# Will this change to a Trainium2 kernel pass its check?

The kernel runs 3 model parts in a row (granite350, mixerl, yuan) on the 8 cores of one Trainium2 chip. It is written with Tile and Bass and kept as a source tree under src/, which a build step joins into one file. The check builds it, runs it in the instruction-level simulator with the race detector on, and compares the outputs with a reference. The source before the change passes.

## The change

~~~diff
--- a/src/common/consts.py
+++ b/src/common/consts.py
@@ -11,27 +11,23 @@
         self.half = region("half", [128, 1], F32, 4)
         self.zeros = region("zeros", [128, 256], BF, 2)
         self.raw = region("raw", [32, 128], BF, 2)
-        self.gains = region("gains", [128, 32], BF, 2)
+        self.gains = [region(f"gains{i}", [128, 16], BF, 2) for i in range(2)]
         self.cols = region("cols", [128, 64], F32, 4)
         self.gain_parts, self.row_parts = [], []
     def gain(self, src, order):
         i = len(self.gain_parts)
-        self.gain_parts.append((self.gains[:, 8 * i : 8 * i + 8], src.rearrange(order, p=128, k=8 if "h" not in order else 4)))
+        self.gain_parts.append((self.gains[i // 2][:, 8 * (i % 2) : 8 * (i % 2) + 8], src.rearrange(order, p=128, k=8 if "h" not in order else 4)))
         return self.cols[:, 8 * i : 8 * i + 8]
     def turned(self, src):
         at, n = sum(b - a for a, b, _ in self.row_parts), src.shape[0] // 128
         self.row_parts.append((at, at + n, src))
         return self.cols[:, 32 + at : 32 + at + n]
-    def load_gains(self, S, eng, sem, a, b):
+    def gain_loads(self, a, b):
         for dst, src in self.gain_parts[a:b]:
-            if len(src.shape) == 3:
-                dst = dst.rearrange("p (h k) -> p h k", h=2)
-            eng.dma_start(out=dst, in_=src).then_inc(sem, 16)
-        return sem, S.loading(sem, self.gains, 16 * (b - a))
-    def load_rows(self, S, eng, sem):
+            yield dst.rearrange("p (h k) -> p h k", h=2) if len(src.shape) == 3 else dst, src
+    def row_loads(self):
         for a, b, src in self.row_parts:
-            eng.dma_start(out=self.raw[a:b, :], in_=src.rearrange("(k p) -> k p", p=128)).then_inc(sem, 16)
-        return sem, S.loading(sem, self.raw, 16 * len(self.row_parts))
+            yield self.raw[a:b, :], src.rearrange("(k p) -> k p", p=128)
     def build(self, S, nc, pid):
         p, g, big = S.pool, nc.gpsimd, self.big
         p.settle(g.memset(self.ident[:], 0.0))
@@ -56,9 +52,9 @@
         n = self.row_parts[-1][1]
         out = bank.bitcast(BF)[:, 0:n]
         S.dve.wait(S.pe, S.pe.mark(nc.tensor.transpose(out, self.raw[0:n, :], self.ident[0:n, 0:n])))
-        nc.vector.tensor_copy(self.cols[:, 16:32], self.gains[:, 16:32])
+        nc.vector.tensor_copy(self.cols[:, 16:32], self.gains[1][:])
         done = S.dve.settle(nc.vector.tensor_copy(self.cols[:, 32 : 32 + n], out))
         S.leave(S.pe, self.raw)
-        S.leave(S.dve, self.gains)
+        S.leave(S.dve, self.gains[1])
         return done
 
--- a/src/common/section.py
+++ b/src/common/section.py
@@ -17,7 +17,6 @@
         self.tc, self.name, self.done = tc, name, {}
         nc = tc.nc
         self.pe, self.act, self.dve, self.pool = (Line(e, s) for e, s in zip((nc.tensor, nc.scalar, nc.vector, nc.gpsimd), sems))
-        self.loads = {}
     def __enter__(self):
         self.body = self.tc.tile_critical(name=self.name, done=self.done)
         self.body.__enter__()
@@ -30,10 +29,6 @@
     def leave(self, line, *tensors):
         if line.n:
             self.done.setdefault((line.sem, line.n), []).extend(t[:] for t in tensors)
-    def loading(self, sem, tensor, count=16):
-        self.loads[sem] = self.loads.get(sem, 0) + count
-        self.done.setdefault((sem, self.loads[sem]), []).append(tensor[:])
-        return self.loads[sem]
 class Beats:
     def __init__(self, tc):
         self.tc, self.k = tc, 0
--- a/src/common/stream.py
+++ b/src/common/stream.py
@@ -3,32 +3,28 @@
 RINGS = 16
 class Stream:
     def __init__(self, arena, tc):
-        self.nc, self.arena, self.n = tc.nc, arena, 0
+        self.tc, self.nc, self.arena, self.n, self.batches = tc, tc.nc, arena, 0, 0
         self.sems = [tc.alloc_semaphore(f"ring{i}") for i in range(RINGS)]
-        self.plan, self.tiles, self.due = [], {}, {}
+        self.plan, self.tiles = [], {}
     def add(self, name, shape, parts):
         self.plan.append((name, shape, parts))
-    def issue(self, S, upto, credits=()):
-        credits = dict(credits)
-        while True:
+    def batch(self, *items, behind=()):
+        self.batches += 1
+        done = {}
+        with self.tc.tile_critical(name=f"stream{self.batches}", done=done):
+            if behind:
+                self.nc.sync.keepalive_nop([self.nc.sync.lower_ap(b[:]) for b in behind])
+            for item in items:
+                for eng, tile, sem, copies in self._upto(item) if isinstance(item, str) else [item]:
+                    for out, src in copies:
+                        eng.dma_start(out=out, in_=src).then_inc(sem, 16)
+                    done.setdefault((sem, 16 * len(copies)), []).extend([tile[:], *(b[:] for b in behind)])
+                    behind = ()
+    def _upto(self, last):
+        name = None
+        while name != last:
             name, shape, parts = self.plan[self.n]
-            sem, slot = self.sems[self.n % RINGS], self.n % SLOTS
-            tile = self.arena.place(name, shape, BF, SLOT * slot)
-            if name in credits:
-                self.nc.sync.wait_ge(S.pe.sem, credits[name])
-            for src, part in parts:
-                self.nc.sync.dma_start(out=part(tile), in_=src).then_inc(sem, 16)
-            self.tiles[name] = tile
-            self.due[name] = (S, sem, S.loading(sem, tile, 16 * len(parts)))
+            tile = self.tiles[name] = self.arena.place(name, shape, BF, SLOT * (self.n % SLOTS))
+            yield self.nc.sync, tile, self.sems[self.n % RINGS], [(part(tile), src) for src, part in parts]
             self.n += 1
-            if name == upto:
-                return
-    def pause(self, *buffers):
-        self.nc.sync.keepalive_nop([self.nc.sync.lower_ap(b[:]) for b in buffers])
-    def need(self, S, line, name):
-        sect, sem, value = self.due[name]
-        if sect is S and line.met.get(sem, 0) < value:
-            line.eng.wait_ge(sem, value)
-            line.met[sem] = value
-        return self.tiles[name]
 
--- a/src/granite350/attention.py
+++ b/src/granite350/attention.py
@@ -9,14 +9,16 @@
 def run(S, nc, k):
     m, c, ar = k.g, k.consts, k.arena
     k.attn = st = State()
-    st.vx_ready = keys.values(S, nc, k)
     for q, mark in enumerate(keys.turn(S, nc, k, 0)):
         st.ready[q] = [mark]
+    rotated = query.rotate(S, nc, k, 1, S.pool, nc.gpsimd)
+    st.max_done[-2] = st.max_done[-1] = S.dve.n
     for t in scores.ORDER:
         scores.unit(S, nc, k, 0, t)
     for q, mark in enumerate(keys.turn(S, nc, k, 1)):
-        st.ready[2 + q] = [mark, query.turn(S, nc, k, 2 + q, (S.pe, 0))]
+        st.ready[2 + q] = [mark, query.turn(S, nc, k, 2 + q, rotated)]
         st.bank_free[q] = st.ready[2 + q][1]
+    st.vx_ready = keys.values(S, nc, k)
     scores.rows(S, nc, k, 0)
     for marks in st.ready.values():
         for mark in marks:
@@ -31,7 +33,8 @@
     flip(S, nc, k, 1)
     S.leave(S.pe, m.kall, m.kT, m.qT, m.mrow, m.vx, m.qr, m.mixN, c.ident, c.mask, c.maskT, *m.p)
     S.leave(S.act, m.kT, m.qT, *m.p)
-    S.leave(S.dve, m.kT, m.mrow, m.mixN, m.mixT, m.small)
+    S.leave(S.dve, m.kT, m.qT, m.mrow, m.mixN, m.mixT, m.small, m.rope_a, m.rope_b, k.cos, k.sin)
+    S.leave(S.pool, m.qr, m.rope_a, m.rope_b)
 def flip(S, nc, k, kp):
     m, c, st = k.g, k.consts, k.attn
     S.pe.wait(S.dve, st.max_done[15])
--- a/src/granite350/front.py
+++ b/src/granite350/front.py
@@ -4,12 +4,9 @@
 from src.common.types import ACT, ALU, BF
 from src.granite350 import config as C
 from src.granite350 import plan, rope
-def load(S, nc, k, *names):
-    tiles = {"x": k.g.x, "cos": k.cos, "sin": k.sin}
-    for name in names:
-        rows = k.w[name].rearrange("(j c i) d -> j c i d", c=8, i=C.OWN)[:, bass.ds(k.pid_sp, 1), :, :]
-        nc.sync.dma_start(out=tiles[name][:], in_=rows).then_inc(k.sems[name], 16)
-        k.loaded[name] = (k.sems[name], S.loading(k.sems[name], tiles[name]))
+def own_rows(k, name, tile):
+    rows = k.w[name].rearrange("(j c i) d -> j c i d", c=8, i=C.OWN)[:, bass.ds(k.pid_sp, 1), :, :]
+    return k.nc.sync, tile, k.sems[name], [(tile[:], rows)]
 def run(S, nc, k):
     m, c, ar = k.g, k.consts, k.arena
     ident, mask = c.build(S, nc, k.pid_pool)
@@ -20,16 +17,13 @@
     S.pe.wait(S.pool, ident)
     S.pe.wait(S.dve, zeros)
     warm.keep(S, nc, k, 5, 10)
-    nc.vector.wait_ge(*k.loaded["gains"])
-    S.dve.settle(nc.vector.tensor_copy(c.cols[:, 0:16], c.gains[:, 0:16]))
-    nc.scalar.wait_ge(*k.loaded["x"])
+    S.dve.settle(nc.vector.tensor_copy(c.cols[:, 0:16], c.gains[0][:]))
     ss = norms.square_sum(S, nc, m.junk0[:], m.x[:], k.ss1)
     S.pool.wait(S.act, ss)
     r1 = norms.rsqrt(S, nc, k.r1, k.ss1, 1 / C.DIM, C.EPS, c.half[:])
     S.pool.wait(S.pool, r1)
     S.pool.wait(S.dve, rest)
     S.pool.settle(nc.gpsimd.memset(m.kT[64:65], 1.0))
-    nc.tensor.wait_ge(*k.loaded["x"])
     flipped = []
     for h in range(2):
         out = ar.bank(h).bitcast(BF)
@@ -40,7 +34,7 @@
         flipped.append(S.dve.mark(nc.vector.tensor_tensor(m.hT[:, 4 * h : 4 * h + 4, :], src, gain, op=ALU.mult)))
     warm.keep(S, nc, k, 5, 8)
     c.turn_masks(S, nc, ar.bank(4), mask)
-    wkv = k.stream.need(S, S.pe, "wkv")
+    wkv = k.stream.tiles["wkv"]
     done = []
     for n in range(2):
         for h in range(2):
@@ -50,8 +44,6 @@
         done.append(t)
     S.dve.wait(S.pe, done[0])
     S.dve.wait(S.pool, r1)
-    nc.vector.wait_ge(*k.loaded["cos"])
-    nc.vector.wait_ge(*k.loaded["sin"])
     a, b = m.rope_a[:, 0:256], m.rope_b[:, 0:256]
     S.dve.settle(rope.products(nc, k, ar.bank(2)[:, 0:256], a, b))
     S.dve.mark(rope.combine(nc.vector, m.kr[:], a, b))
@@ -59,7 +51,7 @@
     S.act.wait(S.pool, r1)
     S.act.mark(nc.scalar.activation(m.v[:], ar.bank(3)[:, 0:256], ACT.Copy, scale=k.r1))
     S.leave(S.pe, m.x, m.hT, wkv, c.ident, c.maskT, c.zeros, *ar.pairs[0:3])
-    S.leave(S.dve, m.hT, m.kr, m.rope_a, m.rope_b, m.vx, m.qT, m.kT, m.small, c.cols, c.gains, c.mask, c.zeros, k.cos, k.sin, *ar.pairs[0:3])
+    S.leave(S.dve, m.hT, m.kr, m.rope_a, m.rope_b, m.vx, m.qT, m.kT, m.small, c.cols, c.gains[0], c.mask, c.zeros, k.cos, k.sin, *ar.pairs[0:3])
     S.leave(S.act, m.x, m.junk0, m.small, m.v, ar.pairs[1])
     S.leave(S.pool, c.ident, c.half, c.tri, c.maskT, m.kT, m.small)
 
--- a/src/granite350/mixout.py
+++ b/src/granite350/mixout.py
@@ -7,13 +7,13 @@
     done = []
     for n in range(2):
         for kp in range(2):
-            wo = k.stream.need(S, S.pe, f"w_o{kp}")
+            wo = k.stream.tiles[f"w_o{kp}"]
             for mark in st.mix_ready[kp]:
                 S.pe.wait(*mark)
             for g in range(4):
                 last = nc.tensor.matmul(ar.bank(4 + n), lhsT=m.mixT[:, kp, g, :], rhs=wo[:, g, 512 * n : 512 * n + 512], start=kp + g == 0, stop=kp == 1 and g == 3)
         done.append(S.pe.mark(last))
-    k.wo_done = done[1]
+    S.leave(S.pe, *[k.stream.tiles[f"w_o{n}"] for n in range(2)])
     rows, flips = [], []
     for n in range(2):
         half = slice(512 * n, 512 * n + 512)
@@ -40,7 +40,7 @@
     nc.gpsimd.tensor_copy(m.xo[:, 0:1024], m.xs[:])
     k.r2_ready = S.pool.settle(norms.power(S, nc, k.r2, k.ss2, 1 / C.DIM, C.EPS, c.half[:]))
     S.pool.mark(nc.gpsimd.tensor_copy(factors(m.xo), k.r2))
-    S.leave(S.pe, m.mixT, m.x1b, *[k.stream.tiles[f"w_o{n}"] for n in range(2)])
+    S.leave(S.pe, m.mixT, m.x1b)
     S.leave(S.dve, m.xs, m.x, m.x1, m.x1b, c.cols)
     S.leave(S.act, m.x1b, m.junk, m.mixT)
     S.leave(S.pool, m.xs, m.xo, m.small, c.half)
--- a/src/granite350/mlp.py
+++ b/src/granite350/mlp.py
@@ -15,22 +15,22 @@
 def carry(k):
     k.hid_ready = dict.fromkeys(k.hid_ready, 0)
     k.silu_done = dict.fromkeys(k.silu_done, 0)
-def hidden(S, nc, k, b, ready=(0, 0), fill=None):
+def hidden(S, nc, k, b, ready=(0, 0)):
     m = k.g
     rows, factor = ((m.xs, k.r2), (m.xr, factors(m.xr)))[b]
     for q, name in enumerate(("w_gate", "w_up")):
         marks = _products(S, nc, k, b, q, name, rows[:, 0:1024].rearrange("p (k t) -> p k t", k=8), ready)
-        k.gate_up_done[b, q] = S.pe.n
+        if b:
+            S.leave(S.pe, *[k.stream.tiles[f"{name}{h}"] for h in range(2)])
         for n in range(2):
             (_silu, _product)[q](S, nc, k, 2 * b + n, marks[n], factor)
         if (b, q) == (1, 0):
             flip(S, nc, k, 0)
             flip(S, nc, k, 1)
-            fill()
 def _products(S, nc, k, b, q, name, rows, ready):
     marks = []
     for h in range(2):
-        w = k.stream.need(S, S.pe, f"{name}{h}")
+        w = k.stream.tiles[f"{name}{h}"]
         S.pe.wait(S.dve, ready[h])
         for n in range(2):
             out = k.arena.bank(4 * b + 2 * q + n)
@@ -62,7 +62,7 @@
 def _down(S, nc, k, b, n):
     m = k.g
     for f in range(2):
-        w = k.stream.need(S, S.pe, f"w_down{f}")
+        w = k.stream.tiles[f"w_down{f}"]
         S.pe.wait(*k.hidT_ready[2 * b + f])
         pairs = [(m.hidT[:, 2 * b + f, i, :], w[:, i, 512 * n : 512 * n + 512]) for i in range(4)]
         mark = accumulate(S, nc, k.arena.bank(4 + 2 * b + n), pairs, first=f == 0, last=f == 1)
@@ -82,8 +82,7 @@
             S.act.mark(nc.scalar.activation(m.part[:, half], ar.bank(6 + n), ACT.Copy, scale=C.RESIDUAL))
         else:
             S.dve.mark(nc.vector.tensor_scalar(m.part[:, half], ar.bank(6 + n), C.RESIDUAL, None, op0=ALU.mult))
-    names = [f"{w}{h}" for w in ("w_gate", "w_up", "w_down") for h in range(2)]
-    S.leave(S.pe, m.xr, m.hidT, *m.hid, k.consts.ident, *[k.stream.tiles[n] for n in names], *ar.pairs)
+    S.leave(S.pe, m.xr, m.hidT, *m.hid, k.consts.ident, *[k.stream.tiles[f"w_down{h}"] for h in range(2)], *ar.pairs)
     S.leave(S.dve, m.xr, m.x1, m.hidT, m.part, *m.hid, *m.sg, *ar.pairs)
     S.leave(S.act, m.xr, m.hidT, m.part, *m.sg, *ar.pairs)
 def rest(S, nc, k):
--- a/src/granite350/query.py
+++ b/src/granite350/query.py
@@ -5,29 +5,29 @@
     m, ar = k.g, k.arena
     done = {}
     for h in range(2):
-        wq = k.stream.need(S, S.pe, f"w_q{h}")
+        wq = k.stream.tiles[f"w_q{h}"]
         for i in range(4):
             for n in range(2):
                 last = nc.tensor.matmul(ar.bank(n), lhsT=m.hT[:, 4 * h + i, :], rhs=wq[:, i, 512 * n : 512 * n + 512], start=h + i == 0, stop=h == 1 and i == 3)
                 if h == 1 and i == 3:
                     done[n] = S.pe.mark(last)
     warm.keep(S, nc, k, 5, 12)
-    for n in range(2):
-        half = slice(512 * n, 512 * n + 512)
-        a, b = m.rope_a[:, half], m.rope_b[:, half]
-        S.dve.wait(S.pe, done[n])
-        if n == 0:
-            S.dve.settle(rope.products(nc, k, ar.bank(n), a, b))
-            k.rotated = S.dve.mark(rope.combine(nc.vector, m.qr[:, half], a, b))
-            for kv in range(2):
-                turn(S, nc, k, kv, (S.dve, k.rotated))
-        else:
-            S.pool.wait(S.dve, S.dve.mark(rope.products(nc, k, ar.bank(n), a, b)))
-            S.pool.mark(rope.combine(nc.gpsimd, m.qr[:, half], a, b))
+    k.q_done = done
+    ready = rotate(S, nc, k, 0, S.dve, nc.vector)
+    for kv in range(2):
+        turn(S, nc, k, kv, ready)
+    k.consts.turn_rows(S, nc, ar.bank(4))
     S.leave(S.pe, m.hT, m.qr, k.consts.ident, k.consts.zeros, ar.pairs[0], ar.pairs[2], ar.pairs[3], *[k.stream.tiles[f"w_q{n}"] for n in range(2)])
-    S.leave(S.dve, m.rope_a, m.rope_b, m.qr, m.qT, m.small, k.cos, k.sin, ar.pairs[0], ar.pairs[3])
+    S.leave(S.dve, m.rope_a, m.rope_b, m.qr, m.qT, m.small, k.cos, k.sin, k.consts.cols, ar.pairs[0], ar.pairs[2], ar.pairs[3])
     S.leave(S.act, m.qT, ar.pairs[3])
-    S.leave(S.pool, m.qr, m.rope_a, m.rope_b)
+def rotate(S, nc, k, n, line, eng):
+    m = k.g
+    half = slice(512 * n, 512 * n + 512)
+    a, b = m.rope_a[:, half], m.rope_b[:, half]
+    if n == 0:
+        S.dve.wait(S.pe, k.q_done[0])
+    line.wait(S.dve, S.dve.mark(rope.products(nc, k, k.arena.bank(n), a, b)))
+    return line, line.mark(rope.combine(eng, m.qr[:, half], a, b))
 def turn(S, nc, k, kv, ready):
     m, c = k.g, k.consts
     line, copy = ((S.act, nc.scalar.copy), (S.dve, nc.vector.tensor_copy))[kv % 2]
--- a/src/mixerl/channels.py
+++ b/src/mixerl/channels.py
@@ -21,7 +21,7 @@
         k.hT_ready[j] = (line, line.mark(copy(m.hT[:, :, 128 * j : 128 * j + 128], out.rearrange("p (i t) -> p i t", i=8))))
 def up(S, nc, k, group):
     m, ar = k.m, k.arena
-    w = k.stream.need(S, S.pe, "m_up")
+    w = k.stream.tiles["m_up"]
     for j in group:
         S.pe.wait(*k.hT_ready[j])
     cols = slice(128 * group[0], 128 * group[-1] + 128)
@@ -33,7 +33,7 @@
         k.gelu_done.append(S.act.mark(nc.scalar.activation(m.gc[:, n, cols], out, ACT.Gelu_apprx_tanh, bias=m.b_up[:, n : n + 1])))
 def down(S, nc, k, group, part):
     m, ar = k.m, k.arena
-    w = k.stream.need(S, S.pe, "m_down")
+    w = k.stream.tiles["m_down"]
     for mark in k.gelu_done:
         S.pe.wait(S.act, mark)
     for mark in k.hT_ready.values():
--- a/src/mixerl/fold.py
+++ b/src/mixerl/fold.py
@@ -1,7 +1,7 @@
 from src.common.types import ALU
 def run(S, nc, k):
     m, ar = k.m, k.arena
-    w = k.stream.need(S, S.pe, "m_up")
+    w = k.stream.tiles["m_up"]
     bias = S.dve.mark(nc.vector.tensor_copy(k.b_c16[:], k.b_c))
     S.pe.wait(S.dve, bias)
     out = ar.bank(7)[:, 0:4]
--- a/src/mixerl/tokens.py
+++ b/src/mixerl/tokens.py
@@ -4,7 +4,7 @@
     for vec, op in ((k.g_t, ALU.mult), (k.b_t, ALU.add)):
         t = S.dve.settle(nc.vector.tensor_tensor(m.ht[:], m.ht[:], vec[:].unsqueeze(1).broadcast_to((128, 3, 128)), op=op))
     S.pe.wait(S.dve, t)
-    w = k.stream.need(S, S.pe, "m_tok")
+    w = k.stream.tiles["m_tok"]
     up, down = w[:, 0:1536].rearrange("p (k n) -> p k n", k=3), w[:, 1536:3072].rearrange("p (k n) -> p k n", k=4)
     gelu = []
     for n in range(4):
--- a/src/schedule.py
+++ b/src/schedule.py
@@ -11,8 +11,8 @@
 from src.granite350 import attention, front, mixout, mlp, query
 from src.granite350 import config as granite_config
 from src.granite350 import plan as granite_plan
-from src.mixerl import channels, fold, hand, output, tokens
-from src.mixerl import config as mixer_config
+from src.mixerl import channels, hand, output, tokens
+from src.mixerl import fold as mixer_fold
 from src.mixerl import plan as mixer_plan
 from src.yuan import fold as yuan_fold
 from src.yuan import hidden
@@ -21,7 +21,7 @@
 from src.yuan import plan as yuan_plan
 def setup(tc, ins, stack):
     nc = tc.nc
-    k = SimpleNamespace(loaded={}, gate_up_done={})
+    k = SimpleNamespace(nc=nc)
     k.arena = ar = Arena(nc, stack)
     k.w = {n.removeprefix("granite350_"): v for n, v in ins.items() if n.startswith("granite350_")}
     mw = {n.removeprefix("mixerl_"): v for n, v in ins.items() if n.startswith("mixerl_")}
@@ -33,7 +33,7 @@
     k.cos, k.sin = region("cos", [128, 32], BF, 2), region("sin", [128, 32], BF, 2)
     k.g_t, k.b_t, k.b_dn = (region(n, [128, 128], BF, 2) for n in ("g_t", "b_t", "b_dn"))
     k.b_c16 = region("b_c16", [128, 8], BF, 2)
-    k.rows = [(k.g_t, mw["g_t0"]), (k.b_t, mw["b_t0"]), (k.b_dn, mw["b_c0down"])]
+    k.rows = {"g_t": (k.g_t, mw["g_t0"]), "b_t": (k.b_t, mw["b_t0"]), "b_dn": (k.b_dn, mw["b_c0down"])}
     k.g_a, k.g_m = (c.gain(k.w[n], granite_plan.ORDER) for n in ("g_a", "g_m"))
     k.g_c, k.b_c = (c.gain(mw[n], "(p k) -> p k") for n in ("g_c0", "b_c0"))
     k.b_tu, k.b_td, k.b_up, k.g_y = (c.turned(v) for v in (mw["b_tu0"], mw["b_td0"], mw["b_c0up"], yw["g_m"]))
@@ -43,65 +43,61 @@
     mixer_plan.loads(k.stream, mw)
     yuan_plan.loads(k.stream, yw)
     k.beats = Beats(tc)
-    k.sems = {n: tc.alloc_semaphore(f"in_{n}") for n in ("x", "cos", "sin", "gains", "late", "rows", "own")}
+    k.sems = {n: tc.alloc_semaphore(f"in_{n}") for n in ("x", "cos", "sin", "gains", "late", "rows", *k.rows)}
     return k
 def run(tc, ins, outs):
     nc = tc.nc
     with ExitStack() as stack:
         k = setup(tc, ins, stack)
-        g, m, y, ar = k.g, k.m, k.y, k.arena
+        g, m, y, c = k.g, k.m, k.y, k.consts
         buffers = [g.kall, g.vall, g.xr, g.got, m.xt, m.ht, m.x2full, *m.got, *m.y1, *y.got, y.y0, *y.y2]
         stack.enter_context(tc.manual_schedule())
         ex = Exchange(tc, stack, buffers, 16)
+        gains = [(eng, c.gains[i], k.sems[n], list(c.gain_loads(2 * i, 2 * i + 2))) for i, (eng, n) in enumerate(((nc.scalar, "gains"), (nc.sync, "late")))]
+        rows = (nc.sync, c.raw, k.sems["rows"], list(c.row_loads()))
+        own = [(nc.sync, tile, k.sems[n], [(tile[:], src[:].unsqueeze(0).broadcast_to((128, 128)))]) for n, (tile, src) in k.rows.items()]
+        cos, sin = (front.own_rows(k, n, t) for n, t in (("cos", k.cos), ("sin", k.sin)))
+        k.stream.batch(gains[0], front.own_rows(k, "x", g.x), "wkv", cos, sin, "w_q1", gains[1], rows, *own)
         with k.beats.section("granite_front") as S:
-            k.loaded["gains"] = k.consts.load_gains(S, nc.scalar, k.sems["gains"], 0, 2)
-            front.load(S, nc, k, "x")
-            k.stream.issue(S, "wkv")
-            front.load(S, nc, k, "cos", "sin")
-            k.stream.issue(S, "w_q1")
-            late(S, nc, k)
             front.run(S, nc, k)
         ex.send(g.kall[:], g.kr[:], repeat="R (j i) f -> S (R i) j f", sizes={"i": 16})
         ex.send(g.vall[:], g.v[:], repeat="R (j i) f -> S (R i) j f", sizes={"i": 16})
         with k.beats.section("granite_query") as S:
             query.project(S, nc, k)
+        k.stream.batch("y_in1", behind=(g.kall, g.vall))
         with k.beats.section("granite_own") as S:
-            k.stream.pause(g.kall, g.vall)
-            k.stream.issue(S, "y_in1")
             attention.run(S, nc, k)
             mixout.run(S, nc, k)
-            k.stream.issue(S, "y_in3", {"y_in2": k.wo_done})
             mlp.own(S, nc, k)
         ex.pair(g.xr[:], g.xo[:])
+        k.stream.batch("y_in3")
+        fold(nc, k, 0, 2)
         with k.beats.section("granite_other") as S:
             mlp.carry(k)
-            S.act.wait(S.dve, k.consts.turn_rows(S, nc, ar.bank(3)))
-            yuan_fold.run(S, nc, k, range(0, 2))
-            mlp.hidden(S, nc, k, 1, fill=lambda: yuan_fold.run(S, nc, k, range(2, 4)))
-            k.stream.issue(S, "y_in7", {f"y_in{4 + i}": k.gate_up_done[1, i // 2] for i in range(4)})
+            mlp.hidden(S, nc, k, 1)
             mlp.down(S, nc, k)
         ex.pair(g.got[:], g.part[:])
+        k.stream.batch("y_in7")
         with k.beats.section("granite_rest") as S:
             mlp.rest(S, nc, k)
-        early = slice(0, granite_config.EARLY)
         with k.beats.section("granite_output") as S:
             mlp.output(S, nc, k)
+        early = slice(0, granite_config.EARLY)
         ex.send(m.xt[:], g.y0[early, :], rearrange="R (j i) (S f) -> S (R i) j f", sizes={"i": 16})
         with k.beats.section("mixer_hand") as S:
             hand.run(S, nc, k)
         ex.send(m.ht[:], m.hn[early, :], rearrange="R (j i) (S f) -> S (R i) j f", sizes={"i": 16})
         with k.beats.section("mixer_wait") as S:
             between(S, nc, k)
-            yuan_fold.run(S, nc, k, range(4, 6))
+        fold(nc, k, 2, 5)
         with k.beats.section("mixer_tokens") as S:
             tokens.run(S, nc, k)
         ex.send(m.x2full[:].rearrange("p c j f -> p c (j f)"), m.x2b[:].rearrange("p j f -> p (j f)"), repeat="R p f -> S p R f")
         with k.beats.section("mixer_fold") as S:
-            fold.run(S, nc, k)
-            yuan_fold.run(S, nc, k, range(6, 8))
+            mixer_fold.run(S, nc, k)
+        fold(nc, k, 5, 8)
+        k.stream.batch("y_down2", behind=(m.x2full,))
         with k.beats.section("mixer_channels0") as S:
-            k.stream.pause(m.x2full)
-            k.stream.issue(S, "y_down2")
             channels.first(S, nc, k)
         ex.send(flat(m.got[0]), flat(m.part[0], True), rearrange="R p (S f) -> S p R f")
         with k.beats.section("mixer_channels1") as S:
@@ -136,12 +132,9 @@
     S.pe.mark(nc.tensor.matmul(k.arena.bank(7)[:, 0:128], lhsT=c.ident[:], rhs=c.ident[:], start=True, stop=True))
     S.leave(S.pe, c.ident, c.zeros, k.arena.pairs[3])
     S.leave(S.pool, c.ident, c.ident32)
-def late(S, nc, k):
-    k.consts.load_gains(S, nc.sync, k.sems["late"], 2, 4)
-    k.consts.load_rows(S, nc.sync, k.sems["rows"])
-    for tile, src in k.rows:
-        nc.sync.dma_start(out=tile[:], in_=src[:].unsqueeze(0).broadcast_to((128, 128))).then_inc(k.sems["own"], 16)
-        S.loading(k.sems["own"], tile)
+def fold(nc, k, a, b):
+    with k.beats.section(f"yuan_fold{a}") as S:
+        yuan_fold.run(S, nc, k, range(a, b))
 def flat(tile, whole=False):
     return tile[:].rearrange("p c j f -> p (c j f)" if whole else "p c j f -> p c (j f)")
 def store(nc, k, outs):
--- a/src/yuan/fold.py
+++ b/src/yuan/fold.py
@@ -1,11 +1,10 @@
 from src.common.types import ACT, ALU
 def run(S, nc, k, blocks):
     for i in blocks:
-        w = k.stream.need(S, S.act, f"y_in{i}")
+        w = k.stream.tiles[f"y_in{i}"]
         second = w[:, 2:4, :].rearrange("p a n -> p (a n)")
         first = w[:, 0:2, :].rearrange("p a n -> p (a n)")
         t = S.act.mark(nc.scalar.activation(second, second, ACT.Copy, scale=k.g_y[:, 8 + i : 9 + i]))
-        k.stream.need(S, S.dve, f"y_in{i}")
         S.dve.wait(S.act, t)
         S.dve.mark(nc.vector.scalar_tensor_tensor(first, first, k.g_y[:, i : i + 1], second, op0=ALU.mult, op1=ALU.add))
         S.leave(S.act, w, k.consts.cols)
--- a/src/yuan/hidden.py
+++ b/src/yuan/hidden.py
@@ -4,7 +4,7 @@
 def run(S, nc, k):
     m, ar = k.y, k.arena
     k.hid_done = []
-    w = [k.stream.need(S, S.pe, f"y_in{i}") for i in range(8)]
+    w = [k.stream.tiles[f"y_in{i}"] for i in range(8)]
     for mark in k.yT_ready:
         S.pe.wait(*mark)
     for b, (a, n) in enumerate(C.HID):
@@ -31,7 +31,7 @@
         bank = ar.bank(4 * (1 - t) + q)
         pairs = []
         for b, (a, n) in enumerate(C.HID):
-            w = k.stream.need(S, S.pe, f"y_down{b // 2}")
+            w = k.stream.tiles[f"y_down{b // 2}"]
             if t == 0:
                 S.pe.wait(S.dve, k.hid_done[b])
             pairs.append((m.hid[0:n, b, 128 * t : 128 * t + 128], w[0:n, b % 2, 512 * q : 512 * q + 512]))
~~~

## Review

The change moves every load out of the sections into tile_critical blocks of Stream.batch, and moves keys.values, the query rotation and the release of several tiles. This look asks how src/granite350/attention.py orders its steps now, and which marks its units, turns and leaves use.

~~~text
$ cat -n src/granite350/attention.py | sed -n '1,80p'
1	from src.common import transpose
2	from src.common.types import BF
3	from src.granite350 import keys, probs, query, scores
4	class State:
5	    def __init__(self):
6	        self.ready, self.vx_ready, self.packs = {}, 0, 0
7	        self.max_done, self.rows_done, self.exp_done, self.values_done = {}, {}, {}, {}
8	        self.normed, self.bank_free, self.mix_ready = {}, {}, {}
9	def run(S, nc, k):
10	    m, c, ar = k.g, k.consts, k.arena
11	    k.attn = st = State()
12	    st.vx_ready = keys.values(S, nc, k)
13	    for q, mark in enumerate(keys.turn(S, nc, k, 0)):
14	        st.ready[q] = [mark]
15	    for t in scores.ORDER:
16	        scores.unit(S, nc, k, 0, t)
17	    for q, mark in enumerate(keys.turn(S, nc, k, 1)):
18	        st.ready[2 + q] = [mark, query.turn(S, nc, k, 2 + q, (S.pe, 0))]
19	        st.bank_free[q] = st.ready[2 + q][1]
20	    scores.rows(S, nc, k, 0)
21	    for marks in st.ready.values():
22	        for mark in marks:
23	            S.pe.wait(*mark)
24	    for kv in range(4):
25	        between = [lambda: None] * (len(probs.PACKS) + 1)
26	        if kv < 3:
27	            between = [lambda t=t: scores.unit(S, nc, k, kv + 1, t) for t in scores.ORDER] + [lambda: None, lambda: scores.rows(S, nc, k, kv + 1)]
28	        else:
29	            between[1] = lambda: flip(S, nc, k, 0)
30	        probs.head(S, nc, k, kv, between)
31	    flip(S, nc, k, 1)
32	    S.leave(S.pe, m.kall, m.kT, m.qT, m.mrow, m.vx, m.qr, m.mixN, c.ident, c.mask, c.maskT, *m.p)
33	    S.leave(S.act, m.kT, m.qT, *m.p)
34	    S.leave(S.dve, m.kT, m.mrow, m.mixN, m.mixT, m.small)
35	def flip(S, nc, k, kp):
36	    m, c, st = k.g, k.consts, k.attn
37	    S.pe.wait(S.dve, st.max_done[15])
38	    S.pe.wait(S.dve, st.normed[2 * kp + 1])
39	    marks = []
40	    for half, (line, copy) in enumerate(((S.act, nc.scalar.copy), (S.dve, nc.vector.tensor_copy))):
41	        bank = k.arena.bank(2 * kp + half).bitcast(BF)
42	        srcs = [m.mixN[:, kp, t].rearrange("p a e -> p (a e)") for t in (2 * half, 2 * half + 1)]
43	        line.wait(S.pe, transpose.blocks(S, nc, c.ident, [bank[:, 0:128], bank[:, 128:256]], srcs))
44	        src = bank[:, 0:256].rearrange("p (j g i) -> p g j i", j=4, g=4)
45	        out = m.mixT[:, kp].rearrange("p g (j i) -> p g j i", j=8)[:, :, 4 * half : 4 * half + 4, :]
46	        marks.append((line, line.mark(copy(out, src))))
47	    st.mix_ready[kp] = marks
~~~

The old order is keys.values at line 12, keys.turn, scores.unit, then query.turn at line 18; the change puts query.rotate on bank 1 before scores.unit and keys.values after the turns. This look asks which banks scores.unit writes and which max_done entry its waits read.

~~~text
$ cat -n src/granite350/scores.py | sed -n '1,60p'
1	from src.common.types import ALU, AX
2	ORDER = (3, 2, 1, 0)
3	def unit(S, nc, k, kv, t):
4	    m, c, st = k.g, k.consts, k.attn
5	    u, turn = 4 * kv + t, 4 * kv + ORDER.index(t)
6	    pair, n = k.arena.pairs[turn % 2], 256 * (t + 1)
7	    S.pe.wait(S.dve, st.max_done.get(turn - 2, 0))
8	    for mark in st.ready[kv]:
9	        S.pe.wait(*mark)
10	    lhsT = m.qT[:, kv, 2 * t : 2 * t + 2].rearrange("p j g i -> p (j g i)")
11	    keys = m.kT[:, kv].rearrange("p b t -> p (b t)")
12	    for a in range(0, n, 512):
13	        b = min(a + 512, n)
14	        nc.tensor.matmul(pair[:, a:b], lhsT=lhsT, rhs=keys[:, a:b], start=True, stop=b < n)
15	    diag = pair[:, 256 * t : n]
16	    last = nc.tensor.matmul(diag, lhsT=c.ident[:], rhs=c.mask[:].rearrange("p b t -> p (b t)"), start=False, stop=True)
17	    S.dve.wait(S.pe, S.pe.mark(last))
18	    inst = nc.vector.tensor_reduce(m.mrow[:, u : u + 1], pair[:, 0:n], axis=AX.X, op=ALU.max, negate=True)
19	    st.max_done[turn] = S.dve.mark(inst)
20	def rows(S, nc, k, kv):
21	    m, c, st = k.g, k.consts, k.attn
22	    out = k.arena.bank(6 + kv % 2)[0:1, :]
23	    S.pe.wait(*st.bank_free.get(kv, (S.dve, 0)))
24	    S.pe.wait(S.dve, st.max_done[4 * kv + 3])
25	    for t in range(4):
26	        u = 4 * kv + t
27	        last = nc.tensor.matmul(out[:, 128 * t : 128 * t + 128], lhsT=m.mrow[:, u : u + 1], rhs=c.ident[:], start=True, stop=True)
28	    S.act.wait(S.pe, S.pe.mark(last))
29	    st.rows_done[kv] = S.act.mark(nc.scalar.copy(m.qT[64:65, kv].rearrange("p j g i -> p (j g i)"), out))
~~~

Lines 6 to 14 put turn 0 on pairs[0] and turn 1 on pairs[1], and line 7 would wait for max_done[-2] or max_done[-1], which the change sets after the rotation. This look asks which banks keys.values and keys.turn use and on which marks they wait, now that values runs later.

~~~text
$ cat -n src/granite350/keys.py | sed -n '1,60p'
1	from src.common import transpose
2	from src.common.types import BF
3	def turn(S, nc, k, kp):
4	    m, c = k.g, k.consts
5	    bank = k.arena.bank(4 + kp).bitcast(BF)
6	    srcs = [m.kall[:, b, 128 * kp : 128 * kp + 128] for b in range(8)]
7	    t = transpose.blocks(S, nc, c.ident, [bank[:, 128 * b : 128 * b + 128] for b in range(8)], srcs)
8	    marks = []
9	    for q, (line, copy) in enumerate(((S.act, nc.scalar.copy), (S.dve, nc.vector.tensor_copy))):
10	        line.wait(S.pe, t)
11	        dst = m.kT[0:64, 2 * kp + q].rearrange("p b t -> p (b t)")
12	        marks.append((line, line.mark(copy(dst, bank[64 * q : 64 * q + 64, :]))))
13	    return marks
14	def values(S, nc, k):
15	    m = k.g
16	    done = S.pool.mark(nc.gpsimd.tensor_copy(m.vx[:, :, :, 0:64], m.vall[:].rearrange("p j (k e) -> p j k e", k=4)))
17	    S.leave(S.pool, m.vx, m.vall)
18	    return done
~~~

Lines 5 to 13 put keys.turn on bank 4 plus kp, and line 16 makes values a Pool copy from vall to vx, marked on S.pool; no bank is used there. This look asks how mark, settle, wait, leave and the section's entry and exit count and order things.

~~~text
$ cat -n src/common/section.py | sed -n '1,60p'
1	class Line:
2	    def __init__(self, eng, sem):
3	        self.eng, self.sem, self.n, self.met = eng, sem, 0, {}
4	    def mark(self, inst):
5	        inst.then_inc(self.sem, 1)
6	        self.n += 1
7	        return self.n
8	    def settle(self, inst):
9	        self.wait(self, self.mark(inst))
10	        return self.n
11	    def wait(self, line, n):
12	        if n > self.met.get(line, 0):
13	            self.eng.wait_ge(line.sem, n)
14	            self.met[line] = n
15	class Section:
16	    def __init__(self, tc, sems, name):
17	        self.tc, self.name, self.done = tc, name, {}
18	        nc = tc.nc
19	        self.pe, self.act, self.dve, self.pool = (Line(e, s) for e, s in zip((nc.tensor, nc.scalar, nc.vector, nc.gpsimd), sems))
20	        self.loads = {}
21	    def __enter__(self):
22	        self.body = self.tc.tile_critical(name=self.name, done=self.done)
23	        self.body.__enter__()
24	        return self
25	    def __exit__(self, *exc):
26	        for line in (self.pe, self.act, self.dve, self.pool):
27	            if line.n:
28	                self.done.setdefault((line.sem, line.n), [])
29	        return self.body.__exit__(*exc)
30	    def leave(self, line, *tensors):
31	        if line.n:
32	            self.done.setdefault((line.sem, line.n), []).extend(t[:] for t in tensors)
33	    def loading(self, sem, tensor, count=16):
34	        self.loads[sem] = self.loads.get(sem, 0) + count
35	        self.done.setdefault((sem, self.loads[sem]), []).append(tensor[:])
36	        return self.loads[sem]
37	class Beats:
38	    def __init__(self, tc):
39	        self.tc, self.k = tc, 0
40	        self.sets = [[tc.alloc_semaphore(f"{e}{i}") for e in ("pe", "act", "dve", "pool")] for i in range(2)]
41	    def section(self, name):
42	        self.k += 1
43	        return Section(self.tc, self.sets[self.k % 2], name)
~~~

This look asks in src/granite350/query.py which bank query.turn uses for each kv, which mark it waits for, and how the old rotation of the second half was released to the next section.

~~~text
$ cat -n src/granite350/query.py | sed -n '1,60p'
1	from src.common import transpose, warm
2	from src.common.types import BF
3	from src.granite350 import rope
4	def project(S, nc, k):
5	    m, ar = k.g, k.arena
6	    done = {}
7	    for h in range(2):
8	        wq = k.stream.need(S, S.pe, f"w_q{h}")
9	        for i in range(4):
10	            for n in range(2):
11	                last = nc.tensor.matmul(ar.bank(n), lhsT=m.hT[:, 4 * h + i, :], rhs=wq[:, i, 512 * n : 512 * n + 512], start=h + i == 0, stop=h == 1 and i == 3)
12	                if h == 1 and i == 3:
13	                    done[n] = S.pe.mark(last)
14	    warm.keep(S, nc, k, 5, 12)
15	    for n in range(2):
16	        half = slice(512 * n, 512 * n + 512)
17	        a, b = m.rope_a[:, half], m.rope_b[:, half]
18	        S.dve.wait(S.pe, done[n])
19	        if n == 0:
20	            S.dve.settle(rope.products(nc, k, ar.bank(n), a, b))
21	            k.rotated = S.dve.mark(rope.combine(nc.vector, m.qr[:, half], a, b))
22	            for kv in range(2):
23	                turn(S, nc, k, kv, (S.dve, k.rotated))
24	        else:
25	            S.pool.wait(S.dve, S.dve.mark(rope.products(nc, k, ar.bank(n), a, b)))
26	            S.pool.mark(rope.combine(nc.gpsimd, m.qr[:, half], a, b))
27	    S.leave(S.pe, m.hT, m.qr, k.consts.ident, k.consts.zeros, ar.pairs[0], ar.pairs[2], ar.pairs[3], *[k.stream.tiles[f"w_q{n}"] for n in range(2)])
28	    S.leave(S.dve, m.rope_a, m.rope_b, m.qr, m.qT, m.small, k.cos, k.sin, ar.pairs[0], ar.pairs[3])
29	    S.leave(S.act, m.qT, ar.pairs[3])
30	    S.leave(S.pool, m.qr, m.rope_a, m.rope_b)
31	def turn(S, nc, k, kv, ready):
32	    m, c = k.g, k.consts
33	    line, copy = ((S.act, nc.scalar.copy), (S.dve, nc.vector.tensor_copy))[kv % 2]
34	    bank = k.arena.bank(6 + kv % 2).bitcast(BF)
35	    S.pe.wait(*ready)
36	    srcs = [m.qr[:, 256 * kv + 64 * g : 256 * kv + 64 * g + 64] for g in range(4)]
37	    t = transpose.blocks(S, nc, c.ident, [bank[0:64, 128 * g : 128 * g + 128] for g in range(4)], srcs)
38	    line.wait(S.pe, t)
39	    src = bank[0:64, 0:512].rearrange("p (g j i) -> p g j i", g=4, i=16)
40	    return line, line.mark(copy(m.qT[0:64, kv].rearrange("p j g i -> p g j i"), src))
~~~

Section.py line 40 gives two semaphore sets that sections alternate over, with counts from zero in each section; query.py line 34 uses banks 6 and 7. Extra fold sections shift that alternation. This look asks where the pages define tile_critical and its done argument.

~~~text
$ grep -rnE 'tile_critical|keepalive_nop|manual_schedule' docs
(library or docs, not printed)
~~~

The page programming-models/02-tile.md covers critical sections from line 118 on, and manual_schedule from line 184 on. This look asks which engines wait at a section's start, what done entries order afterwards, and when their semaphores may be used again.

~~~text
$ cat -n docs/trainium-docs/programming-models/02-tile.md | sed -n '114,192p'
(library or docs, not printed)
~~~

For sections with done=, lines 153 to 158 of the Tile page showed that waits in the body on a listed semaphore are raised by its value at entry, and that Tile orders accesses to tensors which alloc_sbuf_tensor_at placed on shared bytes under different names, where a body begins or ends and in code that lies in no body. Open hazards: rope_a, rope_b and qr now live inside granite_own beside tiles that may share bytes; bank 1 against scores; stream slots; query's bank 4. This look asks where each tile lies.

~~~text
$ grep -rnE 'rope_a|rope_b|place\(|region\(|SLOT|at\(' src
src/schedule.py:33:    k.cos, k.sin = region("cos", [128, 32], BF, 2), region("sin", [128, 32], BF, 2)
src/schedule.py:34:    k.g_t, k.b_t, k.b_dn = (region(n, [128, 128], BF, 2) for n in ("g_t", "b_t", "b_dn"))
src/schedule.py:35:    k.b_c16 = region("b_c16", [128, 8], BF, 2)
src/schedule.py:106:        ex.send(flat(m.got[0]), flat(m.part[0], True), rearrange="R p (S f) -> S p R f")
src/schedule.py:109:        ex.send(flat(m.got[1]), flat(m.part[1], True), rearrange="R p (S f) -> S p R f")
src/schedule.py:113:            ex.send(flat(m.y1[i]), m.y1o[i][:].rearrange("p j f -> p (j f)"), repeat="R p f -> S p R f")
src/schedule.py:145:def flat(tile, whole=False):
src/common/arena.py:2:SLOT, SLOTS = 8192, 13
src/common/arena.py:6:    x=2048, y0=2048, hT=2048, rope_a=4096, rope_b=4096, kr=512, v=512, qr=2048, vx=4160, kT=8192, qT=4096, p=4096,
src/common/arena.py:20:    def place(self, name, shape, dtype, offset):
src/common/arena.py:21:        return self.nc.alloc_sbuf_tensor_at(name, list(shape), dtype, offset=self.base + offset)
src/common/arena.py:28:        return self.place(name, shape, dtype, a + at)
src/common/arena.py:38:        t = self.arena.place(name, shape, dtype, self.at)
src/common/stream.py:1:from src.common.arena import SLOT, SLOTS
src/common/stream.py:15:            sem, slot = self.sems[self.n % RINGS], self.n % SLOTS
src/common/stream.py:16:            tile = self.arena.place(name, shape, BF, SLOT * slot)
src/common/consts.py:6:        self.ident = region("ident", [128, 128], BF, 2)
src/common/consts.py:7:        self.ident32 = region("ident32", [128, 128], F32, 4)
src/common/consts.py:8:        self.tri = region("tri", [128, 128], BF, 2)
src/common/consts.py:9:        self.maskT = region("maskT", [128, 2, 128], BF, 2)
src/common/consts.py:10:        self.mask = region("mask", [128, 2, 128], BF, 2)
src/common/consts.py:11:        self.half = region("half", [128, 1], F32, 4)
src/common/consts.py:12:        self.zeros = region("zeros", [128, 256], BF, 2)
src/common/consts.py:13:        self.raw = region("raw", [32, 128], BF, 2)
src/common/consts.py:14:        self.gains = region("gains", [128, 32], BF, 2)
src/common/consts.py:15:        self.cols = region("cols", [128, 64], F32, 4)
src/granite350/query.py:17:        a, b = m.rope_a[:, half], m.rope_b[:, half]
src/granite350/query.py:28:    S.leave(S.dve, m.rope_a, m.rope_b, m.qr, m.qT, m.small, k.cos, k.sin, ar.pairs[0], ar.pairs[3])
src/granite350/query.py:30:    S.leave(S.pool, m.qr, m.rope_a, m.rope_b)
src/granite350/front.py:55:    a, b = m.rope_a[:, 0:256], m.rope_b[:, 0:256]
src/granite350/front.py:62:    S.leave(S.dve, m.hT, m.kr, m.rope_a, m.rope_b, m.vx, m.qT, m.kT, m.small, c.cols, c.gains, c.mask, c.zeros, k.cos, k.sin, *ar.pairs[0:3])
src/granite350/plan.py:6:    def at(cell, name, shape, dtype=BF, at=0):
src/granite350/plan.py:9:        x=at("x", "x", [128, 1024]),
src/granite350/plan.py:10:        y0=at("y0", "y0", [128, 1024]),
src/granite350/plan.py:11:        hT=at("hT", "hT", [128, 8, 128]),
src/granite350/plan.py:12:        rope_a=at("rope_a", "rope_a", [128, 1024], F32),
src/granite350/plan.py:13:        rope_b=at("rope_b", "rope_b", [128, 1024], F32),
src/granite350/plan.py:14:        kr=at("kr", "kr", [128, 256]),
src/granite350/plan.py:15:        v=at("v", "v", [128, 256]),
src/granite350/plan.py:16:        qr=at("qr", "qr", [128, 1024]),
(95 lines in all)
~~~

The list gave arena.py lines 2 to 38 as the place of cells, slots and regions, with rope_a, rope_b and qr in cells of those names; where the cells start was not shown. This look asks which cells share offsets with rope_a, rope_b, qr and vx.

~~~text
$ cat -n src/common/arena.py | sed -n '1,60p'
1	from src.common.types import F32, U8
2	SLOT, SLOTS = 8192, 13
3	RING, CONST, RECV, WORK = 0, 106496, 110592, 163328
4	END = 212832
5	CELLS = dict(
6	    x=2048, y0=2048, hT=2048, rope_a=4096, rope_b=4096, kr=512, v=512, qr=2048, vx=4160, kT=8192, qT=4096, p=4096,
7	    mixT=2048, mixN=2048, small=512, small2=512, xs=2080, xo=2080, part=2048,
8	)
9	class Arena:
10	    def __init__(self, nc, stack):
11	        self.nc = nc
12	        self.base = -(-nc.sbuf_base // 32) * 32
13	        stack.enter_context(nc.sbuf_tensor("arena", [128, END], U8))
14	        at, self.cells = WORK, {}
15	        for name, size in CELLS.items():
16	            self.cells[name] = (at, at + size)
17	            at += size
18	        assert at <= END, at
19	        self.pairs = [nc.alloc_psum_tensor(f"pair{i}", [128, 1024], F32) for i in range(4)]
20	    def place(self, name, shape, dtype, offset):
21	        return self.nc.alloc_sbuf_tensor_at(name, list(shape), dtype, offset=self.base + offset)
22	    def cell(self, cell, name, shape, dtype, at=0, wide=False):
23	        a, b = self.cells[cell]
24	        size = 4 if dtype == F32 else 2
25	        for d in shape[1:]:
26	            size *= d
27	        assert wide or a + at + size <= b, (name, at, size)
28	        return self.place(name, shape, dtype, a + at)
29	    def bank(self, i):
30	        return self.pairs[i // 2][:, 512 * (i % 2) : 512 * (i % 2) + 512]
31	class Region:
32	    def __init__(self, arena, start, end):
33	        self.arena, self.at, self.end = arena, start, end
34	    def __call__(self, name, shape, dtype, size):
35	        n = size
36	        for d in shape[1:]:
37	            n *= d
38	        t = self.arena.place(name, shape, dtype, self.at)
39	        self.at += -(-n // 32) * 32
40	        assert self.at <= self.end, (name, self.at, self.end)
41	        return t
~~~

This look asks which granite tile in src/granite350/plan.py is put into each cell and at which offset, so that the neighbours of rope_a, rope_b, qr and small can be named.

~~~text
$ cat -n src/granite350/plan.py | sed -n '1,65p'
1	from types import SimpleNamespace
2	from src.common.arena import RECV
3	from src.common.types import BF, F32
4	ORDER = "(h p k) -> p h k"
5	def tensors(ar):
6	    def at(cell, name, shape, dtype=BF, at=0):
7	        return ar.cell(cell, "g_" + name, shape, dtype, at)
8	    return SimpleNamespace(
9	        x=at("x", "x", [128, 1024]),
10	        y0=at("y0", "y0", [128, 1024]),
11	        hT=at("hT", "hT", [128, 8, 128]),
12	        rope_a=at("rope_a", "rope_a", [128, 1024], F32),
13	        rope_b=at("rope_b", "rope_b", [128, 1024], F32),
14	        kr=at("kr", "kr", [128, 256]),
15	        v=at("v", "v", [128, 256]),
16	        qr=at("qr", "qr", [128, 1024]),
17	        vx=at("vx", "vx", [128, 8, 4, 65]),
18	        kT=at("kT", "kT", [128, 4, 8, 128]),
19	        qT=at("qT", "qT", [128, 4, 8, 4, 16]),
20	        p=[at("p", f"p{i}", [128, 512], at=1024 * i) for i in range(4)],
21	        mixT=at("mixT", "mixT", [128, 2, 4, 128]),
22	        mixN=at("mixN", "mixN", [128, 2, 4, 2, 64]),
23	        small=at("small", "small", [128, 64], F32),
24	        mrow=at("small", "mrow", [128, 16], at=256),
25	        junk0=at("mixT", "junk0", [128, 1024]),
26	        x1=at("rope_a", "x1", [128, 1024], F32),
27	        hidT=at("rope_b", "hidT", [128, 4, 4, 128]),
28	        x1b=at("qr", "x1b", [128, 1024]),
29	        xs=at("xs", "xs", [128, 1024]),
30	        xo=at("xo", "xo", [128, 1026]),
31	        sg=[at("p", f"sg{i}", [128, 512], F32, 2048 * i) for i in range(2)],
32	        hid=[at("mixN", f"hid{i}", [128, 512], at=1024 * i) for i in range(2)],
33	        junk=at("qT", "junk", [128, 1024]),
34	        part=at("part", "part", [128, 1024]),
35	        xr=ar.place("g_xr", [128, 1026], BF, RECV + 36352),
36	        got=ar.place("g_got", [128, 1024], BF, RECV + 36352 + 2080),
37	        kall=ar.place("g_kall", [128, 8, 256], BF, RECV),
38	        vall=ar.place("g_vall", [128, 8, 256], BF, RECV + 4096),
39	    )
40	def tile(x, t):
41	    return x.rearrange("p (h c k) -> p h k c", h=2, k=4)[:, t // 4, t % 4, :]
42	def loads(stream, w):
43	    def rows(name, h, cols=slice(0, 1024)):
44	        return w[name].rearrange("(h p k) n -> p h k n", h=2, k=4)[:, h, :, cols]
45	    kv = []
46	    for q, n in enumerate(("w_k", "w_v")):
47	        kv.append((w[n].rearrange("(h p k) n -> p h (k n)", h=2, k=4), lambda t, q=q: t[:, q].rearrange("p (h k) n -> p h (k n)", h=2)))
48	    stream.add("wkv", [128, 2, 8, 256], kv)
49	    for h in range(2):
50	        stream.add(f"w_q{h}", [128, 4, 1024], [(rows("w_q", h), lambda t: t[:])])
51	    wo = w["w_o"].rearrange("(kp kv g e) n -> kp kv e g n", kp=2, kv=2, g=4)
52	    for kp in range(2):
53	        stream.add(f"w_o{kp}", [128, 4, 1024], [(wo[kp, kv], lambda t, kv=kv: t[64 * kv : 64 * kv + 64]) for kv in range(2)])
54	    for name in ("w_gate", "w_up"):
55	        for h in range(2):
56	            stream.add(f"{name}{h}", [128, 4, 1024], [(rows(name, h), lambda t: t[:])])
57	    down = w["w_down"].rearrange("(f p k) n -> f p k n", f=2, k=4)
58	    for f in range(2):
59	        stream.add(f"w_down{f}", [128, 4, 1024], [(down[f], lambda t: t[:])])
~~~

The files showed x1 on the rope_a cell, hidT on rope_b and x1b on qr; the slots of the ring follow load order modulo 13. This look asks which engines write hidT, what own releases of the weights and pairs, and what carry assumes.

~~~text
$ cat -n src/granite350/mlp.py | sed -n '1,78p'
1	from src.common import transpose
2	from src.common.matmul import accumulate
3	from src.common.types import ACT, ALU, BF
4	from src.granite350 import config as C
5	from src.granite350.mixout import factors
6	def own(S, nc, k):
7	    m, ar = k.g, k.arena
8	    k.hid_ready, k.hidT_ready, k.flip_done, k.silu_done = {}, {}, {}, {}
9	    S.act.wait(S.pool, k.r2_ready)
10	    S.dve.wait(S.pool, k.r2_ready)
11	    hidden(S, nc, k, 0, k.x1T_ready)
12	    S.leave(S.pe, m.xs, *[k.stream.tiles[f"{w}{h}"] for w in ("w_gate", "w_up") for h in range(2)], *ar.pairs)
13	    S.leave(S.dve, m.small, *m.hid, *m.sg, *ar.pairs)
14	    S.leave(S.act, m.small, *m.sg, *ar.pairs)
15	def carry(k):
16	    k.hid_ready = dict.fromkeys(k.hid_ready, 0)
17	    k.silu_done = dict.fromkeys(k.silu_done, 0)
18	def hidden(S, nc, k, b, ready=(0, 0), fill=None):
19	    m = k.g
20	    rows, factor = ((m.xs, k.r2), (m.xr, factors(m.xr)))[b]
21	    for q, name in enumerate(("w_gate", "w_up")):
22	        marks = _products(S, nc, k, b, q, name, rows[:, 0:1024].rearrange("p (k t) -> p k t", k=8), ready)
23	        k.gate_up_done[b, q] = S.pe.n
24	        for n in range(2):
25	            (_silu, _product)[q](S, nc, k, 2 * b + n, marks[n], factor)
26	        if (b, q) == (1, 0):
27	            flip(S, nc, k, 0)
28	            flip(S, nc, k, 1)
29	            fill()
30	def _products(S, nc, k, b, q, name, rows, ready):
31	    marks = []
32	    for h in range(2):
33	        w = k.stream.need(S, S.pe, f"{name}{h}")
34	        S.pe.wait(S.dve, ready[h])
35	        for n in range(2):
36	            out = k.arena.bank(4 * b + 2 * q + n)
37	            marks.append(accumulate(S, nc, out, [(rows[:, 4 * h + i, :], w[:, i, 512 * n : 512 * n + 512]) for i in range(4)], first=h == 0, last=h == 1))
38	    return marks[2:]
39	def _silu(S, nc, k, f, mark, factor):
40	    m = k.g
41	    S.act.wait(S.pe, mark)
42	    S.act.wait(S.dve, k.hid_ready.get(f - 2, 0))
43	    bank = k.arena.bank(4 * (f // 2) + f % 2)
44	    k.silu_done[f] = S.act.mark(nc.scalar.activation(m.sg[f % 2][:], bank, ACT.Silu, scale=factor))
45	def _product(S, nc, k, f, mark, factor):
46	    m = k.g
47	    S.dve.wait(S.pe, mark)
48	    S.dve.wait(S.act, k.silu_done[f])
49	    S.dve.wait(S.pe, k.flip_done.get(f - 2, 0))
50	    bank = k.arena.bank(4 * (f // 2) + 2 + f % 2)
51	    k.hid_ready[f] = S.dve.mark(nc.vector.scalar_tensor_tensor(m.hid[f % 2][:], bank, factor, m.sg[f % 2][:], op0=ALU.mult, op1=ALU.mult))
52	def flip(S, nc, k, f):
53	    m, c = k.g, k.consts
54	    out = k.arena.bank(f).bitcast(BF)
55	    S.pe.wait(S.dve, k.hid_ready[f])
56	    S.pe.wait(S.act, k.silu_done[f])
57	    units = m.hid[f % 2][:].rearrange("p (c i) -> p i c", i=4)
58	    k.flip_done[f] = transpose.blocks(S, nc, c.ident, [out[:, 128 * i : 128 * i + 128] for i in range(4)], [units[:, i, :] for i in range(4)])
59	    line, copy = ((S.act, nc.scalar.copy), (S.dve, nc.vector.tensor_copy))[f % 2]
60	    line.wait(S.pe, k.flip_done[f])
61	    k.hidT_ready[f] = (line, line.mark(copy(m.hidT[:, f].rearrange("p k t -> p (k t)"), out[:, 0:512])))
62	def _down(S, nc, k, b, n):
63	    m = k.g
64	    for f in range(2):
65	        w = k.stream.need(S, S.pe, f"w_down{f}")
66	        S.pe.wait(*k.hidT_ready[2 * b + f])
67	        pairs = [(m.hidT[:, 2 * b + f, i, :], w[:, i, 512 * n : 512 * n + 512]) for i in range(4)]
68	        mark = accumulate(S, nc, k.arena.bank(4 + 2 * b + n), pairs, first=f == 0, last=f == 1)
69	    return mark
70	def down(S, nc, k):
71	    m, ar = k.g, k.arena
72	    S.pe.wait(S.act, k.silu_done[3])
73	    own = _down(S, nc, k, 0, 0)
74	    flip(S, nc, k, 2)
75	    flip(S, nc, k, 3)
76	    S.dve.wait(S.pe, own)
77	    S.dve.mark(nc.vector.scalar_tensor_tensor(m.x1[:, 0:512], ar.bank(4), C.RESIDUAL, m.x1[:, 0:512], op0=ALU.mult, op1=ALU.add))
78	    for n, line in enumerate((S.act, S.dve)):
~~~

Lines 12 to 14 of mlp.py showed own releases the gate and up weights on PE and the pairs on PE, DVE and ACT; line 61 writes hidT, on ACT for even f and on DVE for odd f (line 59); carry zeroes hid_ready and silu_done. This look asks which uses of dropped names and sems remain over src/, where pid_sp is set, and whether Yuan's fold releases w on DVE.

~~~text
$ grep -rnE 'need\(|mixer_config|gate_up_done|wo_done|k\.rotated|\.gains|k\.rows|, ar\)|, ar,|pid_sp|sems\["|load_rows|S\.leave\(S\.dve, w|vx_ready' src
src/schedule.py:15:from src.mixerl import config as mixer_config
src/schedule.py:24:    k = SimpleNamespace(loaded={}, gate_up_done={})
src/schedule.py:29:    k.pid_sp, k.pid_pool = nc.sync.partition_id(), nc.gpsimd.partition_id()
src/schedule.py:36:    k.rows = [(k.g_t, mw["g_t0"]), (k.b_t, mw["b_t0"]), (k.b_dn, mw["b_c0down"])]
src/schedule.py:57:            k.loaded["gains"] = k.consts.load_gains(S, nc.scalar, k.sems["gains"], 0, 2)
src/schedule.py:73:            k.stream.issue(S, "y_in3", {"y_in2": k.wo_done})
src/schedule.py:81:            k.stream.issue(S, "y_in7", {f"y_in{4 + i}": k.gate_up_done[1, i // 2] for i in range(4)})
src/schedule.py:119:        pid = k.pid_sp
src/schedule.py:140:    k.consts.load_gains(S, nc.sync, k.sems["late"], 2, 4)
src/schedule.py:141:    k.consts.load_rows(S, nc.sync, k.sems["rows"])
src/schedule.py:142:    for tile, src in k.rows:
src/schedule.py:143:        nc.sync.dma_start(out=tile[:], in_=src[:].unsqueeze(0).broadcast_to((128, 128))).then_inc(k.sems["own"], 16)
src/schedule.py:144:        S.loading(k.sems["own"], tile)
src/common/stream.py:28:    def need(self, S, line, name):
src/common/consts.py:14:        self.gains = region("gains", [128, 32], BF, 2)
src/common/consts.py:19:        self.gain_parts.append((self.gains[:, 8 * i : 8 * i + 8], src.rearrange(order, p=128, k=8 if "h" not in order else 4)))
src/common/consts.py:30:        return sem, S.loading(sem, self.gains, 16 * (b - a))
src/common/consts.py:31:    def load_rows(self, S, eng, sem):
src/common/consts.py:59:        nc.vector.tensor_copy(self.cols[:, 16:32], self.gains[:, 16:32])
src/common/consts.py:62:        S.leave(S.dve, self.gains)
src/granite350/query.py:8:        wq = k.stream.need(S, S.pe, f"w_q{h}")
src/granite350/query.py:21:            k.rotated = S.dve.mark(rope.combine(nc.vector, m.qr[:, half], a, b))
src/granite350/query.py:23:                turn(S, nc, k, kv, (S.dve, k.rotated))
src/granite350/probs.py:39:    S.pe.wait(S.pool, st.vx_ready)
src/granite350/mlp.py:23:        k.gate_up_done[b, q] = S.pe.n
src/granite350/mlp.py:33:        w = k.stream.need(S, S.pe, f"{name}{h}")
src/granite350/mlp.py:65:        w = k.stream.need(S, S.pe, f"w_down{f}")
src/granite350/front.py:10:        rows = k.w[name].rearrange("(j c i) d -> j c i d", c=8, i=C.OWN)[:, bass.ds(k.pid_sp, 1), :, :]
src/granite350/front.py:24:    S.dve.settle(nc.vector.tensor_copy(c.cols[:, 0:16], c.gains[:, 0:16]))
src/granite350/front.py:43:    wkv = k.stream.need(S, S.pe, "wkv")
src/granite350/front.py:62:    S.leave(S.dve, m.hT, m.kr, m.rope_a, m.rope_b, m.vx, m.qT, m.kT, m.small, c.cols, c.gains, c.mask, c.zeros, k.cos, k.sin, *ar.pairs[0:3])
src/granite350/mixout.py:6:    m, c, ar, st = k.g, k.consts, k.arena, k.attn
src/granite350/mixout.py:10:            wo = k.stream.need(S, S.pe, f"w_o{kp}")
src/granite350/mixout.py:16:    k.wo_done = done[1]
src/granite350/attention.py:6:        self.ready, self.vx_ready, self.packs = {}, 0, 0
src/granite350/attention.py:12:    st.vx_ready = keys.values(S, nc, k)
src/mixerl/tokens.py:7:    w = k.stream.need(S, S.pe, "m_tok")
src/mixerl/channels.py:24:    w = k.stream.need(S, S.pe, "m_up")
src/mixerl/channels.py:36:    w = k.stream.need(S, S.pe, "m_down")
src/mixerl/fold.py:4:    w = k.stream.need(S, S.pe, "m_up")
(46 lines in all)
~~~

The printed part of the list showed uses of the dropped names in lines the change edits, pid_sp set in setup at line 29 of schedule.py, and probs.py line 39 waiting for vx_ready; its truncated 46 lines did not show Yuan's fold releasing w on DVE. Questions left open: mixer plan slot order, the exchange, that release. Does the changed kernel pass?

## Verdict

1. The change moves loads from sections into Stream.batch bodies with done lists, rotates the second query half inside granite_own, delays keys.values, turns constant rows in query, and gives the Yuan folds their own sections.
2. Loads had hand waits (need, loaded, credits). Now Tile orders them: for sections with done=, the page's lines 153 to 157 give edge waits, alias ordering and counts relative to entry. w_o is left in mixout, gate and up in mlp.own line 12 and again in hidden. Separate row semaphores give true values.
3. Bank 1: query leaves pairs[0], so DVE waits at the edge; scores.py line 7 waits for max_done[-2] and max_done[-1], set after the products.
4. Weighs most: x1, hidT and x1b share the cells of rope_a, rope_b and qr (plan.py lines 12 to 28), and Tile adds no waits between the instructions of one body. query.py line 35 makes PE wait for Pool's combine; line 38 makes ACT and DVE wait for PE's transposes, so their later writes follow.
5. vx: Pool copies after the combine; probs.py line 39 waits for the new mark. vall stays released.
6. turn_rows uses bank 4; query's added DVE release of pairs[2] covers keys.turn in own.
7. The wait that rotate gives Pool is on DVE's products, which need nothing later, so this wait closes no cycle. Open but likely harmless: mixer slots, exchange internals, Yuan's fold release on DVE.

Forecast: passes.

## The check

~~~text
tile_stack_granite350_mixerl_yuan.py: 37 modules, 1222 lines
Relative error of output 0 in the simulator: 1.540e-03
Relative error of output 1 in the simulator: 3.783e-03
Relative error of output 2 in the simulator: 4.885e-03
1 passed
~~~

## What the pass rests on

The check printed 1 passed, so the three questions left open (mixer slots, exchange, Yuan's release on DVE) did not make it fail, though it does not show why. Without the max_done line, scores.py line 7 falls back to 0 and ready[0] holds an ACT mark. Does the check then report anything on pair0?

The line that sets max_done[-2] and max_done[-1] to S.dve.n makes PE wait for the products of the moved rotation before turn 0 of scores.unit. Turn 0 is unit t=3, which writes all 1024 columns of pairs[0], so also bank 1, from which DVE forms these products. Without the line, scores.py line 7 waits for nothing at turns 0 and 1, and the mark in ready[0] belongs to ACT's copy of the keys. Tile adds no waits between the instructions of one body, so PE can overwrite bank 1 while DVE still reads it. The race detector should report it.

~~~diff
--- a/src/granite350/attention.py
+++ b/src/granite350/attention.py
@@ -12,7 +12,6 @@
     for q, mark in enumerate(keys.turn(S, nc, k, 0)):
         st.ready[q] = [mark]
     rotated = query.rotate(S, nc, k, 1, S.pool, nc.gpsimd)
-    st.max_done[-2] = st.max_done[-1] = S.dve.n
     for t in scores.ORDER:
         scores.unit(S, nc, k, 0, t)
     for q, mark in enumerate(keys.turn(S, nc, k, 1)):
~~~

Likely a data race: the build should succeed, and the race detector should stop the run with a RaceCondition in granite_own between PE's score matmul into pair0 and DVE's rotation products reading bank 1 of pair0.

~~~text
tile_stack_granite350_mixerl_yuan.py: 37 modules, 1221 lines
E   concourse.bass_interp.WorkerRaceCondition: Worker process crashed during simulation: 1 (exit code 1), 2 (exit code 1), 4 (exit code 1), 6 (exit code 1), 7 (exit code 1), 8 (exit code 1)
E   Worker 1 raised bass_rust.PsumBankConflict: PSUM bank conflict (core 0): PE WRITE(pair0) and the earlier DVE READ(pair0) both use PSUM bank 1, partitions 0-31, and nothing orders them: the earlier instruction is DVE instruction #21 and engine PE is only synchronized with DVE instructions through #19. Two engines may not access one 2048-byte PSUM bank within the same 32-partition quadrant at the same time, reads included and whether or not their bytes overlap (here partitions 0-127 on DVE and 0-127 on PE): the bank is one single-ported RAM per partition and the hardware does not arbitrate. On trn2 the NEFF runs to completion and NRT reports TRAINIUM_NC_ERROR_TYPE_PSUM_COLLISION (NRT_EXEC_COMPLETED_WITH_ERR, code 1004), a colliding read can return corrupted data and a colliding Activation or DVE write is mostly dropped; measured for every pairing of a PE write, an Activation read or write and a DVE read or write in one block, clean across quadrants and across banks. Order the two with a semaphore wait, or put them on different banks. (neuron-cc's scheduler fences such pairs, in a p
E   Prior Instruction I-464 : DVE TensorScalarPtr out=[dt.float32@timed_kernel/g_rope_a_101_set+512:[[1024, 128], [1, 512]]] in=[dt.float32@pair0_set+512:[[1024, 128], [1, 512]], dt.float32@timed_kernel/g_small_115_set+1:[[64, 128], [1, 1]], dt.bfloat16@timed_kernel/cos_189_set:[[32, 128], [0, 16], [1, 32]]] op0=AluOpType.mult reverse0=False op1=AluOpType.mult reverse1=False apply_transpose=False is_tensor_scalar_addr=False is_scalar_tensor_tensor=True is_tensor_tensor_scan=False negate_second_output=False  layer=timed_kernel
E   Current Instruction I-471 :  PE Matmult out=[dt.float32@pair0_set+512:[[1024, 128], [1, 512]]] in=[dt.bfloat16@timed_kernel/g_kT_107_set+512:[[4096, 128], [1, 512]], dt.bfloat16@timed_kernel/g_qT_108_set+384:[[2048, 128], [1, 128]]] start_tensor_calc=True stop_tensor_calc=False tile_size=(128, 128) tile_position=(0, 0)  layer=timed_kernel
E   Prior READ AP: PhysicalAccessPattern(ap=[[1024, 128], [1, 512]], offset=512, dtype=dt.float32, dynamic_ap_info=None, memref='pair0', memsetref='pair0_set', shape_register=None, bass_ap=None)
E   Current WRITE AP: PhysicalAccessPattern(ap=[[1024, 128], [1, 512]], offset=512, dtype=dt.float32, dynamic_ap_info=None, memref='pair0', memsetref='pair0_set', shape_register=None, bass_ap=None)
E   Prior Instruction Traceback:
E     File "test_sim_stack_granite350_mixerl_yuan.py", line 1161, in test_tile_stack_granite350_mixerl_yuan
E       _rtest()
E     File "test_sim_stack_granite350_mixerl_yuan.py", line 867, in test_tile_stack_granite350_mixerl_yuan
E       _ret = tile_stack_granite350_mixerl_yuan_kernel(tc, ins, outs)
E     File "src/main.py:11, in tile_stack_granite350_mixerl_yuan_kernel
E       schedule__run(tc, ins, outs)
E     File "src/schedule.py:69, in schedule__run
E       granite350_attention__run(S, nc, k)
E     File "src/granite350/attention.py:14, in granite350_attention__run
E       rotated = granite350_query__rotate(S, nc, k, 1, S.pool, nc.gpsimd)
E     File "src/granite350/query.py:29, in granite350_query__rotate
E       line.wait(S.dve, S.dve.mark(granite350_rope__products(nc, k, k.arena.bank(n), a, b)))
E     File "src/granite350/rope.py:6, in granite350_rope__products
E       last = nc.vector.scalar_tensor_tensor(
E   Current Instruction Traceback:
E     File "test_sim_stack_granite350_mixerl_yuan.py", line 1161, in test_tile_stack_granite350_mixerl_yuan
E       _rtest()
E     File "test_sim_stack_granite350_mixerl_yuan.py", line 867, in test_tile_stack_granite350_mixerl_yuan
E       _ret = tile_stack_granite350_mixerl_yuan_kernel(tc, ins, outs)
E     File "src/main.py:11, in tile_stack_granite350_mixerl_yuan_kernel
E       schedule__run(tc, ins, outs)
E     File "src/schedule.py:69, in schedule__run
E       granite350_attention__run(S, nc, k)
E     File "src/granite350/attention.py:16, in granite350_attention__run
E       granite350_scores__unit(S, nc, k, 0, t)
E     File "src/granite350/scores.py:14, in granite350_scores__unit
E       nc.tensor.matmul(pair[:, a:b], lhsT=lhsT, rhs=keys[:, a:b], start=True, stop=b < n)
E   (The other workers' errors are in this exception's `raised`, and on stderr.)
1 failed
~~~

## Why

In src/granite350/attention.py the change runs query.rotate inside granite_own, where DVE reads bank 1 of pair0 and PE then writes scores there. Setting max_done[-2] to S.dve.n makes line 7 of scores.py hold PE at turn 0 until DVE's products are done. Deleting the line that sets it ended in WorkerRaceCondition: worker 1 raised PsumBankConflict, with DVE's read and PE's write on bank 1 unordered. The runs do not isolate the stream batches, the shared cells or the moved keys.values.

Here PE's score write to bank 1 held behind a PE wait on a DVE count taken after the rotation's read, or in a section after that read with pairs[0] released on DVE, and failed when both stood in one section without that wait.

Read before the verdict: src/granite350/attention.py:1-80, src/granite350/scores.py:1-60, src/granite350/keys.py:1-60, src/common/section.py:1-60, src/granite350/query.py:1-60, docs/trainium-docs/programming-models/02-tile.md:114-192, src/common/arena.py:1-60, src/granite350/plan.py:1-65, src/granite350/mlp.py:1-78.
